# Will this change to a Trainium2 kernel pass its check?

The kernel runs 3 model parts in a row (pythia, gemma, granited) on the 8 cores of one Trainium2 chip. It is written with Tile and Bass and kept as a source tree under src/, which a build step joins into one file. The check builds it, runs it in the instruction-level simulator with the race detector on, and compares the outputs with a reference. The source before the change passes.

## The change

~~~diff
--- a/src/common/columns.py
+++ b/src/common/columns.py
@@ -29,7 +29,7 @@
     def __init__(self, columns, i, f0, width, by_all):
         self.columns, self.i, self.f0, self.width, self.by_all = columns, i, f0, width, by_all
         self.c, self.slot = width // CORES, f0 // CORES
-        self.got, self.every = columns.got[:, i, f0 : f0 + width], columns.output.tile[:, i, f0 : f0 + width]
+        self.got, self.every = columns.got[:, i, f0 : f0 + width], columns.output.tiles[i][:, f0 : f0 + width]
         self.mine = None
     def gather(self):
         columns, c = self.columns, self.c
--- a/src/common/handover.py
+++ b/src/common/handover.py
@@ -2,18 +2,18 @@
 from src.common.names import BF16, CORES
 from src.common.rows import ROWS
 class Output:
-    def __init__(self, layer, tile):
-        self.program, self.nc, self.out, self.tile = layer.program, layer.nc, layer.out, tile
+    def __init__(self, layer, tiles):
+        self.program, self.nc, self.out, self.tiles = layer.program, layer.nc, layer.out, tiles
     @classmethod
-    def place(cls, layer, area, shape):
-        return cls(layer, layer.program.places.place(area, shape, BF16))
+    def place(cls, layer, names, shape):
+        return cls(layer, [layer.program.places.place(name, shape, BF16) for name in names])
     def store(self, where, in_, by_all=False, queue=None):
         cond = {} if by_all else {"cond": self.program.rank_on("sync") < 1}
         return (queue or self.nc.sync).dma_start(out=self.out[where], in_=in_, **cond)
     def own_rows(self, window, out, c, width, key=None):
-        n, x = ROWS, self.tile
-        window.take_own(out, x[:, c, 0 : CORES * width], CORES, lambda rank: [
-            (out[n * b : n * b + n], x[n * rank : n * rank + n, c, b * width : (b + 1) * width]) for b in range(CORES)
+        n, x = ROWS, self.tiles[c]
+        window.take_own(out, x[:, 0 : CORES * width], CORES, lambda rank: [
+            (out[n * b : n * b + n], x[n * rank : n * rank + n, b * width : (b + 1) * width]) for b in range(CORES)
         ], key)
     def own_columns(self, out, rows, width):
         at = bass.ds(self.program.rank_on("gpsimd") * width, width)
--- a/src/gemma/loads.py
+++ b/src/gemma/loads.py
@@ -66,7 +66,7 @@
     yield gains(L)
     for g, tiles in enumerate(GATE_UP):
         for n in range(len(tiles)):
-            yield gate_up(L, g, n, per=5 if g else 1, pace=6)
+            yield gate_up(L, g, n, per=(1, 5, 2)[g], pace=6)
     for late in range(2):
         for n in range(CORES // 2):
             yield w_down(L, late, n)
--- a/src/gemma/plan.py
+++ b/src/gemma/plan.py
@@ -15,7 +15,9 @@
     "tables": area(166.25, 3.25, "p_out", "g_last"),
     "x_rows": area(169.5, 2.25, "p_out", "g_last"),
     "sums": area(171.75, 2.75, "p_out", "r2e"),
-    "w_gu0": area(0, 27, "p_outb", "r0c"),
+    "w_gu0a": area(0, 9, "p_outb", "r0c"),
+    "w_gu0b": area(9, 9, "p_outb", "r0c"),
+    "w_gu0c": area(18, 9, "p_outb", "r0c"),
     "part_o": area(45, 9, "g_attn", "g_late"),
     "xT": area(57.5, 13.5, "g_attn", "g_k"),
     "qT": area(71, 2, "g_attn", "g_o"),
@@ -25,11 +27,12 @@
     "h2T": area(132, 13.5, "g_attn", "r1e"),
     "a_work": area(174.5, 14, "g_attn", "g_last"),
     "q_work": area(193, 4, "g_attn", "g_o"),
-    "junk": area(147.5, 5, "g_attn"),
+    "junk": area(147.5, 5, "g_attn", "g_j"),
     "xT_first": area(188.5, 4.5, "p_out", "g_attn"),
     "small": area(198.5, 8.25, "g_attn", "r2e"),
-    "w_gu1a": area(77.5, 13.5, "g_k", "r1c"),
-    "w_gu1b": area(91, 13.5, "g_o", "r1c"),
+    "w_gu1a": area(77.5, 15, "g_j", "r0e"),
+    "w_gu1b": area(92.5, 4.5, "g_k", "r0e"),
+    "w_gu1c": area(97, 7.5, "g_o", "r0e"),
     "w_gu2a": area(57.5, 13.5, "g_o", "r1e"),
     "w_gu2b": area(104.5, 10.5, "g_o", "r1e"),
     "w_gu2c": area(147.5, 3, "g_o", "r1e"),
@@ -41,19 +44,21 @@
     "w_down01": area(115.5, 10.25, "g_late", "g_d1"),
     "w_down02": area(27, 10.25, "g_late", "g_d2"),
     "w_down03": area(37.25, 10.25, "g_last", "g_d3"),
-    "w_down10": area(77.5, 10.25, "r1d", "r2e"),
+    "w_down10": area(77.5, 10.25, "r1a", "r2e"),
     "w_down11": area(57.5, 10.25, "r2a", "r2e"),
     "w_down12": area(104.5, 10.25, "r2a", "r2e"),
     "w_down13": area(132, 10.25, "r2a", "r2e"),
-    "recv0": area(188.5, 4.5, "g_last", "r2e"),
-    "recv1": area(87.75, 4.5, "r1d", "r2e"),
-    "recv2": area(92.25, 4.5, "r1d", "r2e"),
-    "recv3": area(96.75, 4.5, "r1d", "r2e"),
-    "part": area(193, 4.5, "g_d0", "r2e"),
+    "recv0": area(188.5, 4.5, "g_last", "r0a"),
+    "recv1": area(87.75, 4.5, "r1b", "r2e"),
+    "recv2": area(92.25, 4.5, "r1b", "r2e"),
+    "recv3": area(96.75, 4.5, "r1b", "r2e"),
+    "part0": area(193, 4.5, "g_d0", "r0a"),
+    "part1": area(193, 4.5, "r1e", "r2e"),
     "o_mine": area(174.5, 2.25, "g_d0", "r2e"),
     "work": area(176.75, 3.5, "g_d0", "r2e"),
+    "rows1": area(20, 4.5, "r2c", "r2e"),
     "rows2": area(142.25, 4.5, "r2c", "r2e"),
-    "rows3": area(161.5, 4.5, "r2c", "r2e"),
+    "rows3": area(188.5, 4.5, "r2c", "r2e"),
     "acc": banks(0, 4, "p_out", "g_last"),
     "turned": banks(4, 2, "p_out", "g_last"),
     "short": banks(6, 2, "p_out", "g_last"),
@@ -64,7 +69,8 @@
 for c in range(NCH):
     AREAS[f"recv_o{c}"] = area(27 + 4.5 * c, 4.5, "g_attn", "g_mid" if c < NCH - 1 else "g_late")
 GATE_UP = (
-    ((0, 18, "w_gu0"),), ((0, 9, "w_gu1a"), (9, 18, "w_gu1b")),
+    ((0, 6, "w_gu0a"), (6, 12, "w_gu0b"), (12, 18, "w_gu0c")),
+    ((0, 10, "w_gu1a"), (10, 13, "w_gu1b"), (13, 18, "w_gu1c")),
     ((0, 9, "w_gu2a"), (9, 16, "w_gu2b"), (16, 18, "w_gu2c")),
 )
 SCRATCH = {
@@ -84,7 +90,7 @@
         "h2T0": ("h2T0", [P, 1, CORES, DS]),
         "h2T": ("h2T", [P, NCH - 1, CORES, DS]),
     }, arrivals=3 * NCH, counted=True),
-    "end0": Spec({"recv0": ("recv0", [P, CORES, DS])}, 6, counted=True),
+    "end0": Spec({"recv0": ("recv0", [P, CORES, DS])}, 5, counted=True),
     "end1": Spec({f"recv{c}": (f"recv{c}", [P, CORES, DS]) for c in range(1, NCH)}, 12, counted=True),
 }
 
--- a/src/gemma/qkv.py
+++ b/src/gemma/qkv.py
@@ -6,7 +6,7 @@
 from src.gemma.tables import rotary
 def step_sq(L, c):
     junk = L.scratch("junk", [P, D], BF16)
-    square_sum(L.nc, junk[:], L.x.tile[:, c, 0:D], L.ss_x[:, c : c + 1])
+    square_sum(L.nc, junk[:], L.x.tiles[c][:, 0:D], L.ss_x[:, c : c + 1])
 def step_rs(L, c):
     mean_plus_eps(L.nc, L.r_x[:, c : c + 1], L.ss_x[:, c : c + 1], D, EPS)
 def step_rp(L, c):
@@ -14,7 +14,7 @@
     inverse_root_pool(L.nc, r, r, L.consts.columns[-0.5][:])
 def step_tx(L, c, g):
     tp = L.ps_x[c, g] = L.turned([P, 6, TC])
-    x = L.x.tile[:, c, 0:D].rearrange("t (p k) -> t k p", k=KD)
+    x = L.x.tiles[c][:, 0:D].rearrange("t (p k) -> t k p", k=KD)
     transposes(L.nc, [(tp[:, i, :], x[:, 6 * g + i, :]) for i in range(6)], L.ident[:])
 def step_xe(L, c, g):
     if c not in L.xT:
--- a/src/gemma/stage_attention.py
+++ b/src/gemma/stage_attention.py
@@ -20,30 +20,34 @@
 }
 STEPS = """
 sq0 rs0 rp0 kve0 kvx0 tx10 sq1 tx11 xe10 xe11 tx12 rs1
-xe12 rp1 k1 q0 v1 rq0 qa1 kve1 rk0 kvx1 take_x_rows rows sq2 tx20 tx21 xe20 tx22 q1 xe22 xe21 tq0 tk0 qe0 qa2 ke0
+xe12 rp1 k1 q0 v1 rq0 qa1 kve1 rk0 kvx1 take_x_rows rows sq2 tx20 tx21 xe20 tx22 enter_j q1 xe22 xe21 tq0 tk0 qe0 qa2 ke0
 rq1 s0 k2 th0 mm0 ex0 tx30 sq3 v2 pn0 rs2 xe30 rp2 tp0 tx31 q2 xe31 pe0 rs3 rk1 kve2 a0 tx32
 kvx2 me0 tq1 o00 qe1 o01 od00 o02 oc01 o03 od02 tk1 oc03 o04 ke1 o05 xe32 px00 rp3 o06 oc05 s1
 od06 o07 th1 od04 k3 oc07 mm1 px01 enter_k ex1 v3 pn1 rq2 qa3 kve3 kvx3 add_one_to_gains rk2 tq2 tp1 q3 pe1 qe2 tk2 a1
 ke2 rq3 me1 enter_o s2 o10 th2 o11 ap0 oc11 mm2 od10 ex2 tq3 o12 o13 ya0 od12 qe3 pn2 ts0 oc13 yg0 o14
-o15 ra0 tp2 rk3 rb0 oc15 o16 o17 px10 oc17 x10 pe2 tk3 od14 yc0 a2 od16 me2 tz0 ke3 px11 o20 rc0
-s3 rd0 od20 o21 o22 h0 oc21 o23 th3 o24 th20 mm3 o25 he0 od24 ex3 hx0 pn3 tp3 o26 pe3 od26 oc23
-o27 oc25 a3 oc27 ap1 me3 px21 o30 ya1 o31 oc31 ts1 o32 ra1 yg1 o33 rb1 od22 oc33 x11 px20 o34
+o15 ra0 tp2 rk3 rb0 oc15 o16 o17 warm5 px10 oc17 x10 pe2 tk3 od14 yc0 a2 od16 me2 tz0 ke3 px11 o20 rc0
+s3 rd0 od20 o21 o22 h0 oc21 o23 th3 o24 th20 mm3 o25 warm4 he0 od24 ex3 hx0 pn3 tp3 o26 pe3 od26 oc23
+o27 oc25 a3 oc27 warm4 ap1 me3 px21 o30 ya1 o31 oc31 ts1 o32 ra1 yg1 o33 rb1 od22 oc33 x11 px20 o34
 o35 od30 yc1 od32 tz1 px30 enter_mid w0 load_third rc1 rd1 h1 g0 oc35 th21 u0 he1 hx1 gm0 o36 od36 ap2 ya2 ts2 o37 ra2
 w1 rb2 oc37 od34 yg2 px31 x12 yc2 tz2 enter_late g1 u1 rc2 rd2 h2 gm1 w2 th22 g2 he2 hx2 u2 gm2 w3 g3 u3 gm3
 w4 g4 ap3 enter_last ya3 u4 gm4 ts3 ra3 yg3 rb3 x13 w5 g5 yc3 tz3 u5 gm5 rc3 rd3 h3 w6 g6 th23 he3 hx3 open_end u6 gm6
 early w7 g7 u7 gm7 w8 g8 u8 gm8
 """
+def enter_j(L):
+    L.exchange.settle_key("x_rows")
+    L.arena.enter("g_j")
+    L.loads.until("gate_up10")
 def enter_k(L):
-    L.exchange.settle_key("x_rows")
     L.arena.enter("g_k")
-    L.loads.until("gate_up10")
+    L.loads.until("gate_up11")
 def enter_o(L):
     L.arena.enter("g_o")
-    L.loads.until("gate_up11")
+    for key in ("gate_up12", "gate_up20"):
+        L.loads.until(key)
 def load_third(L):
-    section = L.loads.until("gate_up20")
+    section = L.loads.until("gate_up21")
     L.stream.hold_section(section, L.h2_arrived, "leave the DMA engines to the exchanges of the first chunk")
-    for key in ("gate_up21", "gate_up22", "w_down00"):
+    for key in ("gate_up22", "w_down00"):
         L.loads.until(key)
 def enter_mid(L):
     L.arena.enter("g_mid")
@@ -58,7 +62,7 @@
     L.arena.enter("g_last")
     L.loads.until("w_down03")
 TABLE.update({
-    "enter_k": enter_k, "enter_o": enter_o, "enter_mid": enter_mid, "load_third": load_third, "enter_late": enter_late,
+    "warm": lambda L, n: L.consts.warm_up(L.acc([P, 512]), n), "enter_j": enter_j, "enter_k": enter_k, "enter_o": enter_o, "enter_mid": enter_mid, "load_third": load_third, "enter_late": enter_late,
     "enter_last": enter_last,
 })
 def first_steps(L, y0):
--- a/src/gemma/stage_down.py
+++ b/src/gemma/stage_down.py
@@ -11,7 +11,7 @@
     if b % 2 == 0:
         L.pieces += 1
         L.exchange.settle_key(("part", L.pieces - PARTS))
-        L.part[c, b // 2] = L.pieces, L.place("part", [P, 2, DS], BF16, bufs=PARTS)
+        L.part[c, b // 2] = L.pieces, L.place(f"part{min(c, 1)}", [P, 2, DS], BF16, bufs=PARTS)
     ps = L.acc([P, DS])
     columns = slice(b % 2 * DS, (b % 2 + 1) * DS)
     late, n = min(c, 1), max(c - 1, 0)
@@ -38,22 +38,25 @@
         L.o_mine[:, c, :], L.y2[c][:], r3[:], L.x1[:, c, :], ALU.mult, ALU.add
     )
 def rows_at(L, c):
-    return L.y.tile if c == 0 else L.t[("recv0", "rows2", "rows3")[c - 1]]
+    return L.t[f"rows{c}"] if c else L.y.tiles[0]
 def finish(L, c):
     if c:
-        L.layout.send_to_root(L.end_rows if c > 1 else L.end0, rows_at(L, c)[:], L.o_mine[:, c, :])
+        L.layout.send_to_root(L.end_rows, rows_at(L, c)[:], L.o_mine[:, c, :])
     else:
         L.layout.gather(L.end0, rows_at(L, c), L.o_mine[:, c, :])
 def store(L, c):
     tile = rows_at(L, c)
-    Output(L, tile).store(slice(c * TC, (c + 1) * TC), tile[:].rearrange("t b f -> t (b f)"))
+    Output(L, [tile]).store(slice(c * TC, (c + 1) * TC), tile[:].rearrange("t b f -> t (b f)"))
 def open_first(L):
-    L.y = Output.place(L, "y1", [P, CORES, DS])
-    L.open_window("end0", L.y.tile)
+    L.y = Output.place(L, ["y1"], [P, CORES, DS])
+    L.open_window("end0", *L.y.tiles)
 def begin(L):
     L.beside, L.pieces = "_beside", 0
     L.exchange.settle()
     L.o_mine = L.place("o_mine", [P, NCH, DS], BF16)
+def settle_parts(L):
+    for piece in range(L.pieces - PARTS, L.pieces):
+        L.exchange.settle_key(("part", piece + 1))
 class Beside:
     def __init__(self, L):
         self.L = L
@@ -64,11 +67,11 @@
         step = lambda do: lambda *numbers: do(self.L, *numbers)
         return {
             "D": step(project_down), "X": step(exchange_piece), "S": step(sum_rows), "N": step(row_norm),
-            "F": step(finish), "Y": step(store), "O": step(lambda L: L.open_window("end1")),
+            "F": step(finish), "Y": step(store), "P": step(settle_parts), "O": step(lambda L: L.open_window("end1")),
             "W": step(lambda L, n: L.loads.some(n)), **late_words(step),
         }
     def place(self):
-        return [self.L.tile(f"rows{c}", [P, CORES, DS], BF16, f"rows{c}") for c in (2, 3)]
+        return [self.L.tile(f"rows{c}", [P, CORES, DS], BF16, f"rows{c}") for c in range(1, NCH)]
     def use(self, window):
         self.L.end_rows = window
 
--- a/src/granited/plan.py
+++ b/src/granited/plan.py
@@ -19,18 +19,19 @@
     "g_d3": {0: "q1 27 v0 31"},
     "g_rows": {0: "v1 35 o0 39 o1 43"},
     "r0a": {0: "gu0 150.5"},
-    "r0b": {0: "gu1 115.5 d0 161.5"},
-    "r0c": {0: "gu2 27"},
-    "r0d": {0: "gu3 35 d1 43 d2 0 d3 4", 1: "k0 8 k1 12 kv 16 q0 20"},
-    "r0e": {1: "q1 150.5 v0 154.5 v1 115.5 o0 119.5 o1 27 gu0 31"},
-    "r1a": {1: "gu1 0 gu2 8 d0 161.5 d1 43 d2 39"},
-    "r1b": {1: "gu3 16 d3 150.5"},
-    "r1c": {2: "k0 154.5 k1 115.5"},
-    "r1d": {2: "kv 119.5 q0 27"},
-    "r1e": {2: "q1 31 v0 35 v1 0 o0 4 o1 8 gu0 12"},
-    "r2a": {2: "gu1 39 gu2 150.5 d0 20"},
-    "r2b": {2: "gu3 115.5 d1 27 d2 31"},
-    "r2c": {2: "d3 35"},
+    "r0s": {0: "gu1 188.5"},
+    "r0b": {0: "gu2 115.5 d0 161.5"},
+    "r0c": {0: "gu3 27"},
+    "r0d": {0: "d1 35 d2 39 d3 43", 1: "k0 0 k1 4 kv 8 q0 12 q1 16 v0 20"},
+    "r0e": {1: "v1 150.5 o0 154.5 o1 115.5 gu0 188.5 gu1 27"},
+    "r1a": {1: "gu2 0 gu3 35 d0 43 d1 161.5 d2 119.5"},
+    "r1b": {1: "d3 8", 2: "k0 12 k1 16"},
+    "r1c": {2: "kv 20 q0 150.5"},
+    "r1d": {2: "q1 154.5 v0 115.5"},
+    "r1e": {2: "v1 0 o0 4 o1 27 gu0 35"},
+    "r2a": {2: "gu1 8"},
+    "r2b": {2: "gu2 150.5"},
+    "r2c": {2: "gu3 115.5 d0 16 d1 31 d2 43 d3 161.5"},
 }
 LAST_USE = {"kv": "a", "q": "a", "v": "b", "o": "c", "gu": "d", "d": "e"}
 def pages(stage):
@@ -48,6 +49,6 @@
         yield name, (f"gathered{n}", shape)
 WINDOWS = {
     "gathers0": Spec(dict(gathered(0, "mix xm hid xa")), 11, counted=True),
-    "gathers1": Spec(dict(gathered(1, "last")), 3, counted=True),
+    "gathers1": Spec(dict(gathered(1, "last")), 4, counted=True),
 }
 
--- a/src/granited/stage_decoder.py
+++ b/src/granited/stage_decoder.py
@@ -10,17 +10,17 @@
 LN_EXP, TANH = "natural_log_exp_and_others", "gelu_apprx_tanh_and_others"
 INPUT = (
     "D00 D01 X00 g_d1 L2 D02 D03 X01 g_d2 L2 rope D04 D05 X02 g_d3 L2 D06 D07 X03 g_rows L3 keys0 keys1 keys2 keys3 "
-    "r0a L1 U00 S0 U01 G0 N0 F0 V00 V01 M0 U10 U11 G1 begin first Y0"
+    "r0a L1 U00 S0 U01 G0 N0 F0 P r0s L1 V00 V01 M0 U10 U11 G1 V10 V11 M1 U20 U21 G2 begin first Y0"
 )
 ORDERS = (
-    "kv q score r0b open0 L2 soft V10 turn mix r0c L1 tanh V11 M1 U20 U21 G2 V20 V21 M2 input out "
-    "r0d L8 U30 U31 G3 V30 V31 M3 gate_up silu r0e U40 U41 G4 V40 V41 M4 L6 down send U50 U51 G5 ahead "
-    "next0 next1 next2 next3 V50",
-    "r1a L5 kv q score r1b L2 soft V51 turn mix r1c L2 tanh M5 U60 U61 G6 V60 V61 M6 out r1d L2 W1 O U70 U71 G7 V70 V71 M7 "
-    "gate_up silu r1e U80 U81 G8 V80 V81 M8 L6 down send ahead next0 next1 next2 next3 D10 D11 X10",
-    "r2a W1 L1 kv q score r2b W1 L1 soft D20 turn mix tanh D21 X20 D30 D31 X30 D12 D13 X11 r2c open1 W1 L5 out "
-    "D22 D23 X21 D32 D33 X31 D14 D15 X12 D24 D25 X22 D34 D35 X32 r2d gate_up silu D16 D17 X13 D26 D27 X23 D36 D37 X33 "
-    "r2e down S1 N1 F1 S2 N2 F2 S3 N3 F3 stores_behind Y1 Y2 Y3",
+    "kv q score r0b open0 L2 soft V20 turn mix r0c L1 tanh V21 M2 U30 U31 G3 V30 input out "
+    "r0d L9 V31 M3 U40 U41 G4 V40 V41 M4 gate_up silu r0e L5 U50 U51 G5 V50 V51 M5 down send ahead "
+    "next0 next1 next2 next3 U60",
+    "r1a L5 kv q score r1b W1 L3 O soft V60 turn mix r1c L2 tanh U61 G6 V61 M6 U70 U71 G7 out r1d L2 V70 V71 M7 U80 U81 G8 "
+    "gate_up silu r1e L4 V80 V81 M8 D10 D11 X10 down send ahead next0 next1 next2 next3 D20 D21 X20 D30 D31 X30",
+    "r2a W1 L1 kv q score r2b W1 L1 soft D12 turn mix tanh D13 X11 D22 D23 X21 D32 D33 X31 r2c open1 W1 L5 out "
+    "D14 D15 X12 D24 D25 X22 D34 D35 X32 r2d gate_up silu D16 D17 X13 D26 D27 X23 D36 D37 X33 "
+    "r2e down last S1 N1 F1 S2 N2 F2 S3 N3 F3 stores_behind Y1 Y2 Y3",
 )
 def begin(L, y):
     L.nc.scalar.preload_act_table_set(LN_EXP)
@@ -42,7 +42,7 @@
 def run(L, before):
     alloc_keys(L)
     for l, order in enumerate((INPUT + " " + ORDERS[0], *ORDERS[1:])):
-        names = [f"r{l}{part}" for part in "abcde"] + "g_d1 g_d2 g_d3 g_rows".split()
+        names = [f"r{l}{part}" for part in "abcde"] + "g_d1 g_d2 g_d3 g_rows r0s".split()
         stages = {name: (lambda stage: lambda: L.arena.enter(stage))(name) for name in names}
         run_script(order, {
             **stages, **before.words(), "L": lambda n: L.w.some(n),
@@ -58,17 +58,18 @@
             "tanh": lambda: L.nc.scalar.preload_act_table_set(TANH), "input": lambda: L.residual.load(L.tables.x_own),
             "out": lambda: out(L, l), "gate_up": lambda: gate_up(L, l), "silu": lambda: gather_hid(L, l),
             "ahead": lambda: ahead(L), "down": lambda: down_proj(L, l), "send": lambda: send(L, l),
+            "last": lambda: last(L, L.residual.last(L.y)),
         }, nc=L.nc)
     see_all(L.tc, L.nc.sync, [*L.stream.seen, *L.exchange.seen])
-    finish(L, L.residual.last(L.y))
-def finish(L, res):
+    y = Output(L, [L.t["last"]])
+    y.store(slice(None), y.tiles[0][:].rearrange("b r n -> b (r n)"), by_all=True, queue=L.nc.scalar)
+    L.exchange.settle()
+def last(L, res):
     nc = L.nc
     o = L.small("osb", [B, 128, 2], BF16)
     for t in range(2):
         ps = L.ring("products", [B, 128], BF16)
         transposes(nc, [(ps[:], res[:, 32 * t : 32 * t + 32])], L.ident[:])
         copy_in_turn(nc, t + 1)(o[:, :, t], ps[:])
-    y = Output(L, L.gather("last", o[:].rearrange("b q t -> b (q t)"), "o"))
-    y.store(slice(None), y.tile[:].rearrange("b r n -> b (r n)"), by_all=True, queue=nc.scalar)
-    L.exchange.settle()
+    L.gather("last", o[:].rearrange("b q t -> b (q t)"), "o")
 
--- a/src/granited/tables.py
+++ b/src/granited/tables.py
@@ -51,7 +51,7 @@
         self.sign = sel32[:, _C_SGN:_C_END]
     def take_x(self, y):
         L = self.L
-        self.x_all = y.tile[0:B].rearrange("t b f -> t (b f)")[:, 0:D]
+        self.x_all = y.tiles[0][0:B].rearrange("t b f -> t (b f)")[:, 0:D]
         self.x_own = L.shelf("consts").tile("x_own", [B, 256], BF16)
         y.own_columns(self.x_own[:], self.x_all, 256)
     def rope(self, ps):
--- a/src/pythia/stage_out.py
+++ b/src/pythia/stage_out.py
@@ -6,7 +6,7 @@
 from src.pythia.config import D, HW, MIX_TILES, NT
 from src.pythia.plan import REGIONS, SPLIT
 SCRIPT = (
-    "m0 s0 m1 s1 r0 g0 gain m2 s2 r1 g1 early m3 half s3 r2 g2 m4 s4 r3 g3 m5 s5 r4 g4 m6 s6 r5 g5 m7 s7 r6 g6 m8 s8 m9 s9 "
+    "m0 s0 m1 s1 r0 g0 gain m2 s2 r1 g1 early m3 half s3 r2 g2 m4 load s4 r3 g3 m5 load s5 r4 g4 m6 s6 r5 g5 m7 s7 r6 g6 m8 s8 m9 s9 "
     "tx00 tx01 xe00 xe01 r7 g7 tx02 xe02 k0 r8 v0 r9 g9 qa0"
 )
 def load_residual(L):
@@ -28,8 +28,8 @@
         for t in range(NT)[tiles]:
             nc.gpsimd.tensor_tensor(out=xbs[:, t, :], in0=xs[:, t, :], in1=bias[:], op=ALU.add)
 def begin(L):
-    L.y = Output.place(L, "y0", [P, NT, D])
-    L.open_window("out_window", L.y.tile)
+    L.y = Output.place(L, [f"y0{i}" for i in range(NT)], [P, D])
+    L.open_window("out_window", *L.y.tiles)
     L.columns = Columns(L, L.out_window, REGIONS, L.got, L.xbs, L.y, late=3, by_all=2)
     L.next_bank = 2
 def run(L, others):
--- a/src/schedule.py
+++ b/src/schedule.py
@@ -10,13 +10,15 @@
 from src.pythia import stage_norm as pythia_norm
 from src.pythia import stage_out as pythia_out
 from src.pythia.plan import WINDOWS
-STAGES = "p_norm p_attn p_up p_out p_outb g_attn g_k g_o g_mid g_late g_last g_d0 g_d1 g_d2 g_d3 g_rows".split()
+STAGES = "p_norm p_attn p_up p_out p_outb g_attn g_j g_k g_o g_mid g_late g_last g_d0 g_d1 g_d2 g_d3 g_rows".split()
 STAGES += [f"r{l}{part}" for l in range(3) for part in "abcde"]
+STAGES.insert(STAGES.index("r0b"), "r0s")
 SHARED = {
     "consts": area(206.75, 1, "p_norm", "r2e"),
-    "y0": area(77.5, 20, "p_out", "g_attn"),
     "y1": area(161.5, 4.5, "g_last", "r0a"),
 }
+for i in range(4):
+    SHARED[f"y0{i}"] = area(77.5 + 5 * i, 5, "p_out", "g_attn" if i < 3 else "g_j")
 def half(program, gemma):
     program.arena.enter("p_outb")
     gemma.loads.until("gate_up00")
@@ -34,7 +36,7 @@
     pythia_out.begin(pythia)
     pythia_out.run(pythia, {
         **gemma_attention.first_steps(gemma, pythia.y), "gain": lambda: spread_gain_a(gemma),
-        "early": gemma.build_early, "half": lambda: half(program, gemma),
+        "early": gemma.build_early, "half": lambda: half(program, gemma), "load": lambda: gemma.loads.some(1),
     })
     enter("g_attn")
     gemma_attention.run(gemma, {"early": lambda L: granited.load_early()})
~~~

## Review

The change moves tiles, stages, window counts and script orders. Which files make up src/, and where may areas and windows be defined?

~~~text
$ wc -l src/*
     1 src/NAME
   206 src/build.py
    90 src/common/arena.py
    10 src/common/attention.py
    71 src/common/columns.py
    28 src/common/consts.py
   106 src/common/exchange.py
    20 src/common/handover.py
    17 src/common/names.py
    41 src/common/norms.py
    25 src/common/order.py
    31 src/common/pe.py
    51 src/common/program.py
    21 src/common/relay.py
    38 src/common/rows.py
    73 src/common/stream.py
    12 src/common/sums.py
    21 src/common/weights.py
    53 src/gemma/attention.py
    28 src/gemma/config.py
    31 src/gemma/layer.py
    72 src/gemma/loads.py
    95 src/gemma/oproj.py
    89 src/gemma/plan.py
    65 src/gemma/qkv.py
    73 src/gemma/stage_attention.py
    73 src/gemma/stage_down.py
    40 src/gemma/stage_up.py
    27 src/gemma/tables.py
    72 src/granited/attend.py
    21 src/granited/config.py
    35 src/granited/layer.py
    41 src/granited/loads.py
    50 src/granited/mlp.py
    52 src/granited/plan.py
    76 src/granited/project.py
    46 src/granited/residual.py
    73 src/granited/stage_decoder.py
    76 src/granited/tables.py
    15 src/main.py
    69 src/pythia/attention.py
    32 src/pythia/config.py
    52 src/pythia/loads.py
    33 src/pythia/mlp.py
    52 src/pythia/norm.py
    47 src/pythia/plan.py
    24 src/pythia/qkv.py
    32 src/pythia/stage_attention.py
    90 src/pythia/stage_norm.py
    49 src/pythia/stage_out.py
    43 src/pythia/tables.py
    44 src/schedule.py
  2632 total
~~~

The listing answers which files exist; by their names arena.py, exchange.py and the three plan.py files likely carry memory and windows. How does arena.py place an area and retire it at a stage, and does it check overlaps?

~~~text
$ cat -n src/common/arena.py | sed -n '1,80p'
1	from itertools import combinations
2	from typing import NamedTuple
3	import concourse.bass as bass
4	from src.common.names import F32, P, size_of
5	KB = 1024
6	SBUF_BYTES = 831 * 256
7	BANK = 2048
8	PSUM_BYTES = 8 * BANK
9	DMA_ALIGN = 256
10	class Area(NamedTuple):
11	    start: int
12	    size: int
13	    first: str
14	    last: str
15	    banks: bool = False
16	    def meets(self, other):
17	        return self.start < other.start + other.size and other.start < self.start + self.size
18	def area(start_kb, size_kb, first, last=None):
19	    return Area(int(start_kb * KB), int(size_kb * KB), first, last or first)
20	def banks(start, count, first, last=None):
21	    return Area(start * BANK, count * BANK, first, last or first, banks=True)
22	class Arena:
23	    def __init__(self, tc, stages, plans):
24	        self.tc, self.order = tc, {stage: n for n, stage in enumerate(stages)}
25	        self.areas = {(owner, name): a for owner, plan in plans.items() for name, a in plan.items()}
26	        self.now, self.stage = 0, stages[0]
27	        self.check()
28	    def check(self):
29	        for who, a in self.areas.items():
30	            assert a.start + a.size <= (PSUM_BYTES if a.banks else SBUF_BYTES), f"area {who} ends too high"
31	        sbuf = {who: a for who, a in self.areas.items() if not a.banks}
32	        for (x, a), (y, b) in combinations(sbuf.items(), 2):
33	            together = self.order[a.first] <= self.order[b.last] and self.order[b.first] <= self.order[a.last]
34	            assert not (together and a.meets(b)), (
35	                f"areas {x} and {y} are live together and share bytes; free then: "
36	                + str(self.free(max(a.first, b.first, key=self.order.get)))
37	            )
38	    def free(self, stage):
39	        n, at, gaps = self.order[stage], 0, []
40	        live = [a for a in self.areas.values() if not a.banks and self.order[a.first] <= n <= self.order[a.last]]
41	        for a in sorted(live) + [Area(SBUF_BYTES, 0, stage, stage)]:
42	            if a.start > at:
43	                gaps.append((at / KB, (a.start - at) / KB))
44	            at = max(at, a.start + a.size)
45	        return gaps
46	    def __enter__(self):
47	        self._sb = self.tc.tile_pool(name="arena", bufs=1)
48	        self._ps = self.tc.tile_pool(name="banks", bufs=1, space=bass.MemoryType.PSUM)
49	        self.sb, self.ps = self._sb.__enter__(), self._ps.__enter__()
50	        return self
51	    def __exit__(self, *args):
52	        self._ps.__exit__(*args)
53	        self._sb.__exit__(*args)
54	    def enter(self, stage):
55	        assert self.order[stage] >= self.now, stage
56	        self.now, self.stage = self.order[stage], stage
57	    def tile(self, owner, name, shape, dtype, at, bufs):
58	        a = self.areas[owner, name]
59	        assert self.order[a.first] <= self.now <= self.order[a.last], f"{owner}'s area {name} is not live"
60	        slot = -(-size_of(shape, dtype) // BANK) * BANK if a.banks else size_of(shape, dtype)
61	        assert at + bufs * slot <= a.size, f"{owner}'s area {name} is too small"
62	        place = f"{owner}_{name}_{at}"
63	        pool = self.ps if a.banks else self.sb
64	        return pool.tile(list(shape), dtype, name=place, tag=place, bufs=bufs, offset=a.start + at)
65	class Places:
66	    def __init__(self, arena, owner):
67	        self.arena, self.owner, self.shelves = arena, owner, {}
68	    def place(self, area, shape, dtype, at=0, bufs=1):
69	        assert at % 32 == 0, (area, at)
70	        return self.arena.tile(self.owner, area, shape, dtype, at, bufs)
71	    def bank(self, area, shape=(P, 512), dtype=F32, n=0):
72	        return self.arena.tile(self.owner, area, shape, dtype, n * BANK, 1)
73	    def ring(self, area, shape, dtype=F32):
74	        return self.arena.tile(self.owner, area, shape, dtype, 0, self.arena.areas[self.owner, area].size // BANK)
75	    def shelf(self, area):
76	        if area not in self.shelves:
77	            self.shelves[area] = Shelf(self, area)
78	        return self.shelves[area]
79	class Shelf:
80	    def __init__(self, places, area):
~~~

arena.py lines 28 to 37 assert, for each SBUF pair live in overlapping stages, that they share no bytes, and skip banks. The listing shows exchange.py with 106 lines. How does it count arrivals per window, which semaphores do windows use, and what do settle_key and settle wait for?

~~~text
$ cat -n src/common/exchange.py | sed -n '1,80p'
1	from typing import NamedTuple
2	import concourse.bass as bass
3	from concourse.libnrt import PhysicalAddress, get_dma_mask_from_physical, logical_to_physical_core_id
4	from src.common.names import CORES, ENG, GROUP
5	from src.common.order import no_dep
6	GATHER = "R p f -> S p R f"
7	SCATTER = "R p S f -> S p R f"
8	RING = 64
9	IN_FLIGHT = 6
10	DMA_ENGINES = 16
11	class Spec(NamedTuple):
12	    buffers: dict
13	    arrivals: int
14	    counted: bool = False
15	    @property
16	    def slots(self):
17	        return self.arrivals + (IN_FLIGHT if self.counted else 0)
18	class Exchange:
19	    def __init__(self, tc):
20	        self.tc, self.nc = tc, tc.nc
21	        self.sent = []
22	        self.seen = []
23	        self.windows = 0
24	    def open(self, name, buffers, slots, counted=False):
25	        self.windows += 1
26	        return Window(self, name, buffers, slots, counted)
27	    def settle(self, left=0):
28	        while len(self.sent) > left:
29	            self.wait_sent(0)
30	    def settle_key(self, key):
31	        for i in reversed(range(len(self.sent))):
32	            if self.sent[i][4] == key:
33	                self.wait_sent(i)
34	    def wait_sent(self, i):
35	        window, slot, n, source, _ = self.sent.pop(i)
36	        window.cc.wait_inc(slot, n, acquire_for_writing=[source], block_collective=True)
37	        window.free_sent.append(slot)
38	class Window:
39	    def __init__(self, exchange, name, buffers, slots, counted):
40	        self.exchange, self.counted = exchange, counted
41	        every = [b[:] for b in buffers]
42	        sems = RING if exchange.windows == 1 else slots
43	        with exchange.tc.collective(replica_groups=GROUP, sems=sems, shared_outs=every, stream=name) as cc:
44	            cc.wait_entry_barrier(synchronizes=every)
45	        self.cc, self.free, self.free_sent = cc, list(cc.sems)[-slots:], []
46	    def slot(self):
47	        return self.free.pop(0)
48	    def sent_slot(self):
49	        if not self.counted:
50	            return None
51	        self.exchange.settle(IN_FLIGHT - 1)
52	        return self.free_sent.pop() if self.free_sent else self.slot()
53	    def gather(self, out, in_, pattern, key=None, **sizes):
54	        self._broadcast("repeat", out, in_, pattern, key, sizes)
55	    def scatter(self, out, in_, pattern, key=None, **sizes):
56	        self._broadcast("rearrange", out, in_, pattern, key, sizes)
57	    def _broadcast(self, form, out, in_, pattern, key, sizes):
58	        sent, recv = self.sent_slot(), self.slot()
59	        inc = self.cc.remote_dma_broadcast_einops(
60	            out, in_, remote_sem=recv, local_sem=sent, sizes=sizes or None, **{form: pattern}
61	        )
62	        self.exchange.seen.append(self.cc.wait_inc(recv, inc, acquire=[out]).ins)
63	        if self.counted:
64	            n = self.exchange.nc.gpsimd.remote_dma_broadcast_local_sem_inc
65	            self.exchange.sent.append((self, sent, n, in_, key))
66	        else:
67	            self.exchange.seen.append(self.cc.last_trigger.ins)
68	    def send(self, moves_of, engines, out, source, arrivals, key=None):
69	        sent, recv = self.sent_slot(), self.slot()
70	        ends = set()
71	        for arm in self.exchange.tc.SwitchCoreId([ENG.Pool], n=128):
72	            rank = arm.logical % CORES
73	            moves = moves_of(rank)
74	            self.cc.remote_dma_fused(transfers_to(arm, moves, recv.sem, engines), local_sem=sent)
75	            ends.add(len(moves) * engines)
76	            if arrivals(rank):
77	                self.cc.wait_inc(recv, arrivals(rank), acquire=[out])
78	        (end,) = ends
79	        self.exchange.sent.append((self, sent, end, source, key))
80	    def to_pair(self, halves, mine):
~~~

exchange.py shows each broadcast taking a slot from a fixed list. What do the steps project_down and exchange_piece and the Beside class in stage_down.py do around the part tiles and the end0 window?

~~~text
$ cat -n src/gemma/stage_down.py | sed -n '1,73p'
1	from src.common.handover import Output
2	from src.common.names import ALU, BF16, CORES, F32, P
3	from src.common.norms import square_sum
4	from src.common.pe import accumulate, copy_in_turn
5	from src.gemma.config import DS, MJ, NCH, TC
6	from src.gemma.oproj import power, row_mean, row_sum
7	from src.gemma.stage_up import late_words
8	PARTS = 4
9	def project_down(L, c, b):
10	    nc = L.nc
11	    if b % 2 == 0:
12	        L.pieces += 1
13	        L.exchange.settle_key(("part", L.pieces - PARTS))
14	        L.part[c, b // 2] = L.pieces, L.place("part", [P, 2, DS], BF16, bufs=PARTS)
15	    ps = L.acc([P, DS])
16	    columns = slice(b % 2 * DS, (b % 2 + 1) * DS)
17	    late, n = min(c, 1), max(c - 1, 0)
18	    accumulate(nc, ps[:], [(L.hid[late][:, k, n, :], L.w_down[late, b // 2][:, k, columns]) for k in range(MJ)])
19	    copy_in_turn(nc, b)(L.part[c, b // 2][1][:, b % 2, :], ps[:])
20	def exchange_piece(L, c, n):
21	    number, part = L.part[c, n]
22	    L.layout.scatter(L.end1 if c else L.end0, L.t[f"recv{c}"][:, 2 * n : 2 * n + 2, :], part[:], ("part", number))
23	def sum_rows(L, c):
24	    nc = L.nc
25	    L.ps_y2[c] = L.short([P, DS])
26	    L.layout.add_parts(L.ps_y2[c], L.t[f"recv{c}"])
27	    L.st_mine[2, c] = L.shelf("work").tile("ss2", [P, 1], F32, bufs=2)
28	    squares = L.shelf("work").tile("squares", [P, DS], BF16, bufs=2)
29	    square_sum(nc, squares[:], L.ps_y2[c][:], L.st_mine[2, c][:])
30	    L.y2[c] = L.shelf("work").tile("y2", [P, DS], F32, bufs=2)
31	    nc.vector.tensor_tensor(L.y2[c][:], L.ps_y2[c][:], L.gains[:, 2, :], ALU.mult)
32	def row_norm(L, c):
33	    total = row_sum(L, L.st_mine[2, c])
34	    r3 = L.shelf("work").tile("r3", [P, 1], F32, bufs=2)
35	    row_mean(L, r3, total)
36	    power(L, r3)
37	    L.nc.vector.scalar_tensor_tensor(
38	        L.o_mine[:, c, :], L.y2[c][:], r3[:], L.x1[:, c, :], ALU.mult, ALU.add
39	    )
40	def rows_at(L, c):
41	    return L.y.tile if c == 0 else L.t[("recv0", "rows2", "rows3")[c - 1]]
42	def finish(L, c):
43	    if c:
44	        L.layout.send_to_root(L.end_rows if c > 1 else L.end0, rows_at(L, c)[:], L.o_mine[:, c, :])
45	    else:
46	        L.layout.gather(L.end0, rows_at(L, c), L.o_mine[:, c, :])
47	def store(L, c):
48	    tile = rows_at(L, c)
49	    Output(L, tile).store(slice(c * TC, (c + 1) * TC), tile[:].rearrange("t b f -> t (b f)"))
50	def open_first(L):
51	    L.y = Output.place(L, "y1", [P, CORES, DS])
52	    L.open_window("end0", L.y.tile)
53	def begin(L):
54	    L.beside, L.pieces = "_beside", 0
55	    L.exchange.settle()
56	    L.o_mine = L.place("o_mine", [P, NCH, DS], BF16)
57	class Beside:
58	    def __init__(self, L):
59	        self.L = L
60	    @property
61	    def y(self):
62	        return self.L.y
63	    def words(self):
64	        step = lambda do: lambda *numbers: do(self.L, *numbers)
65	        return {
66	            "D": step(project_down), "X": step(exchange_piece), "S": step(sum_rows), "N": step(row_norm),
67	            "F": step(finish), "Y": step(store), "O": step(lambda L: L.open_window("end1")),
68	            "W": step(lambda L, n: L.loads.some(n)), **late_words(step),
69	        }
70	    def place(self):
71	        return [self.L.tile(f"rows{c}", [P, CORES, DS], BF16, f"rows{c}") for c in (2, 3)]
72	    def use(self, window):
73	        self.L.end_rows = window
~~~

The change replaces many page offsets in granited/plan.py. What sizes do its areas have, and how do pages() and gathered() turn the strings into areas?

~~~text
$ cat -n src/granited/plan.py | sed -n '1,52p'
1	from src.common.arena import area, banks
2	from src.common.exchange import Spec
3	from src.common.names import CORES, P
4	from src.granited.config import B
5	AREAS = {
6	    "gathered0": area(166.25, 5, "r0b", "r2e"),
7	    "gathered1": area(0, 4, "r2c", "r2e"),
8	    "table32": area(76.25, 0.75, "g_mid", "r2e"),
9	    "consts": area(71, 5.25, "g_mid", "r2e"),
10	    "kt": area(180.25, 8.25, "g_d0", "r2a"),
11	    "small": area(123.5, 8.5, "r0a", "r2e"),
12	    "products": banks(4, 4, "g_d0", "r2e"),
13	    "keys": banks(4, 4, "g_d0", "r2e"),
14	    "warming": banks(0, 1, "r1a", "r2e"),
15	}
16	PAGES = {
17	    "g_d1": {0: "k0 150.5 k1 154.5"},
18	    "g_d2": {0: "kv 115.5 q0 119.5"},
19	    "g_d3": {0: "q1 27 v0 31"},
20	    "g_rows": {0: "v1 35 o0 39 o1 43"},
21	    "r0a": {0: "gu0 150.5"},
22	    "r0b": {0: "gu1 115.5 d0 161.5"},
23	    "r0c": {0: "gu2 27"},
24	    "r0d": {0: "gu3 35 d1 43 d2 0 d3 4", 1: "k0 8 k1 12 kv 16 q0 20"},
25	    "r0e": {1: "q1 150.5 v0 154.5 v1 115.5 o0 119.5 o1 27 gu0 31"},
26	    "r1a": {1: "gu1 0 gu2 8 d0 161.5 d1 43 d2 39"},
27	    "r1b": {1: "gu3 16 d3 150.5"},
28	    "r1c": {2: "k0 154.5 k1 115.5"},
29	    "r1d": {2: "kv 119.5 q0 27"},
30	    "r1e": {2: "q1 31 v0 35 v1 0 o0 4 o1 8 gu0 12"},
31	    "r2a": {2: "gu1 39 gu2 150.5 d0 20"},
32	    "r2b": {2: "gu3 115.5 d1 27 d2 31"},
33	    "r2c": {2: "d3 35"},
34	}
35	LAST_USE = {"kv": "a", "q": "a", "v": "b", "o": "c", "gu": "d", "d": "e"}
36	def pages(stage):
37	    for l, words in PAGES[stage].items():
38	        words = words.split()
39	        yield from ((l, key, float(at)) for key, at in zip(words[::2], words[1::2]))
40	for stage in PAGES:
41	    for l, key, at in pages(stage):
42	        tag = key.rstrip("0123456789")
43	        last = (f"r{l - 1}e" if l else "g_rows") if tag == "k" else f"r{l}{LAST_USE[tag]}"
44	        AREAS[f"{key}_{l}"] = area(at, 8 if tag == "gu" else 4, stage, last)
45	def gathered(n, names):
46	    for name in names.split():
47	        shape = [B, CORES, 256] if name == "last" else [P, CORES, 4 * B if name == "hid" else 2 * B]
48	        yield name, (f"gathered{n}", shape)
49	WINDOWS = {
50	    "gathers0": Spec(dict(gathered(0, "mix xm hid xa")), 11, counted=True),
51	    "gathers1": Spec(dict(gathered(1, "last")), 3, counted=True),
52	}
~~~

The change alters many areas of gemma/plan.py. Which areas remain unchanged around the changed ones, and with what stages and sizes?

~~~text
$ cat -n src/gemma/plan.py | sed -n '1,80p'
1	from src.common.arena import area, banks
2	from src.common.exchange import Spec
3	from src.common.names import CORES, P
4	from src.gemma.config import DS, NCH, TC
5	AREAS = {
6	    "w_k": area(97.5, 4.5, "p_out", "g_k"),
7	    "w_v": area(102, 4.5, "p_out", "g_k"),
8	    "w_q": area(106.5, 9, "p_out", "g_k"),
9	    "w_o": area(115.5, 9, "p_out", "g_mid"),
10	    "rotary": area(124.5, 2, "p_out", "g_mid"),
11	    "gain_row": area(152.5, 4.5, "p_out", "g_attn"),
12	    "gain_a": area(157, 4.5, "p_out", "g_k"),
13	    "kv_all": area(161.5, 4, "p_out", "g_o"),
14	    "mask": area(165.5, 0.75, "p_out", "g_o"),
15	    "tables": area(166.25, 3.25, "p_out", "g_last"),
16	    "x_rows": area(169.5, 2.25, "p_out", "g_last"),
17	    "sums": area(171.75, 2.75, "p_out", "r2e"),
18	    "w_gu0": area(0, 27, "p_outb", "r0c"),
19	    "part_o": area(45, 9, "g_attn", "g_late"),
20	    "xT": area(57.5, 13.5, "g_attn", "g_k"),
21	    "qT": area(71, 2, "g_attn", "g_o"),
22	    "kT": area(73, 2, "g_attn", "g_o"),
23	    "kv_mine": area(75, 2, "g_attn", "g_o"),
24	    "h2T0": area(127.5, 4.5, "g_attn", "g_last"),
25	    "h2T": area(132, 13.5, "g_attn", "r1e"),
26	    "a_work": area(174.5, 14, "g_attn", "g_last"),
27	    "q_work": area(193, 4, "g_attn", "g_o"),
28	    "junk": area(147.5, 5, "g_attn"),
29	    "xT_first": area(188.5, 4.5, "p_out", "g_attn"),
30	    "small": area(198.5, 8.25, "g_attn", "r2e"),
31	    "w_gu1a": area(77.5, 13.5, "g_k", "r1c"),
32	    "w_gu1b": area(91, 13.5, "g_o", "r1c"),
33	    "w_gu2a": area(57.5, 13.5, "g_o", "r1e"),
34	    "w_gu2b": area(104.5, 10.5, "g_o", "r1e"),
35	    "w_gu2c": area(147.5, 3, "g_o", "r1e"),
36	    "act0": area(145.5, 1, "g_mid", "g_last"),
37	    "act1": area(145.5, 1.5, "g_rows", "r1e"),
38	    "hid0": area(54.25, 2.25, "g_mid", "g_d3"),
39	    "hid1": area(47.5, 6.75, "g_rows", "r2e"),
40	    "w_down00": area(150.5, 10.25, "g_o", "g_d0"),
41	    "w_down01": area(115.5, 10.25, "g_late", "g_d1"),
42	    "w_down02": area(27, 10.25, "g_late", "g_d2"),
43	    "w_down03": area(37.25, 10.25, "g_last", "g_d3"),
44	    "w_down10": area(77.5, 10.25, "r1d", "r2e"),
45	    "w_down11": area(57.5, 10.25, "r2a", "r2e"),
46	    "w_down12": area(104.5, 10.25, "r2a", "r2e"),
47	    "w_down13": area(132, 10.25, "r2a", "r2e"),
48	    "recv0": area(188.5, 4.5, "g_last", "r2e"),
49	    "recv1": area(87.75, 4.5, "r1d", "r2e"),
50	    "recv2": area(92.25, 4.5, "r1d", "r2e"),
51	    "recv3": area(96.75, 4.5, "r1d", "r2e"),
52	    "part": area(193, 4.5, "g_d0", "r2e"),
53	    "o_mine": area(174.5, 2.25, "g_d0", "r2e"),
54	    "work": area(176.75, 3.5, "g_d0", "r2e"),
55	    "rows2": area(142.25, 4.5, "r2c", "r2e"),
56	    "rows3": area(161.5, 4.5, "r2c", "r2e"),
57	    "acc": banks(0, 4, "p_out", "g_last"),
58	    "turned": banks(4, 2, "p_out", "g_last"),
59	    "short": banks(6, 2, "p_out", "g_last"),
60	    "acc_beside": banks(0, 2, "g_d0", "r2e"),
61	    "turned_beside": banks(2, 1, "g_d0", "r2e"),
62	    "short_beside": banks(3, 1, "g_d0", "r2e"),
63	}
64	for c in range(NCH):
65	    AREAS[f"recv_o{c}"] = area(27 + 4.5 * c, 4.5, "g_attn", "g_mid" if c < NCH - 1 else "g_late")
66	GATE_UP = (
67	    ((0, 18, "w_gu0"),), ((0, 9, "w_gu1a"), (9, 18, "w_gu1b")),
68	    ((0, 9, "w_gu2a"), (9, 16, "w_gu2b"), (16, 18, "w_gu2c")),
69	)
70	SCRATCH = {
71	    "junk": {"junk": 1}, "q_work": {"by_cos": 1, "by_sin": 1, "rotated": 4},
72	    "a_work": {
73	        "s": 2, "prob": 2, "probT": 2, "mix_mine": 2, "yg": 2, "junk_y": 1, "h2": 1, "h2_left": 1, "x1t": 3,
74	        "neg_max": 3, "sums": 3, "inv": 3, "st": 4, "su": 4, "r1": 4, "r2": 4,
75	    },
76	}
77	WINDOWS = {
78	    "pair": Spec({
79	        "kv_all": ("kv_all", [P, NCH, 2, 2, TC]),
80	        "x_rows": ("x_rows", [P, NCH, DS]),
~~~

Before the change end0 carries scatter steps, one gather and the send to the root of chunk 1; gathers1 holds last, and the pages have last uses. Hazards to decide: bytes of recv0, part0, y0 and pages; slot counts; the new warm steps taking an acc bank. What does oproj.py hold in acc banks?

~~~text
$ cat -n src/gemma/oproj.py | sed -n '1,80p'
1	from src.common.exchange import GATHER
2	from src.common.names import ALU, BF16, CORES, F32, P
3	from src.common.norms import inverse_root_pool, mean_plus_eps, square_sum
4	from src.common.pe import accumulate, product, transposes
5	from src.common.rows import ROWS
6	from src.gemma.config import D, DS, EPS
7	def step_o(L, c, b):
8	    ps = L.ps_y[c, b] = L.acc([P, DS])
9	    accumulate(L.nc, ps[:], [
10	        (L.mix_mine[c][:, half, :], L.w_o[half][:, b * DS : (b + 1) * DS]) for half in range(2)
11	    ])
12	def o_part(L, c):
13	    if c not in L.part_o:
14	        L.exchange.settle_key(("part_o", c - 2))
15	        L.part_o[c] = L.place("part_o", [P, CORES, DS], BF16, bufs=2)
16	    return L.part_o[c]
17	def step_od(L, c, b):
18	    L.nc.vector.tensor_copy(o_part(L, c)[:, b, :], L.ps_y[c, b][:])
19	def step_oc(L, c, b):
20	    L.nc.scalar.copy(o_part(L, c)[:, b, :], L.ps_y[c, b][:])
21	def step_px(L, c, half):
22	    blocks = slice(4 * half, 4 * half + 4)
23	    L.layout.scatter(L.rows, L.t[f"recv_o{c}"][:, blocks, :], L.part_o[c][:, blocks, :], ("part_o", c))
24	def row_sum(L, sums):
25	    total = L.turned([P, 1], F32)
26	    L.layout.row_sums(total, sums)
27	    return total
28	def row_mean(L, r, total):
29	    mean_plus_eps(L.nc, r[:], total[:], D, EPS)
30	def power(L, r):
31	    inverse_root_pool(L.nc, r[:], r[:], L.consts.columns[-0.5][:])
32	def step_ap(L, c):
33	    L.ps_sum[c] = L.short([P, DS])
34	    L.layout.add_parts(L.ps_sum[c], L.t[f"recv_o{c}"])
35	def step_ya(L, c):
36	    L.st_mine[0, c] = L.scratch("st", [P, 1], F32)
37	    junk = L.scratch("junk_y", [P, DS], BF16)
38	    square_sum(L.nc, junk[:], L.ps_sum[c][:], L.st_mine[0, c][:])
39	def step_yg(L, c):
40	    L.yg[c] = L.scratch("yg", [P, DS], F32)
41	    L.nc.vector.tensor_tensor(L.yg[c][:], L.ps_sum[c][:], L.gains[:, 0, :], ALU.mult)
42	def step_ts(L, c):
43	    L.total[0, c] = row_sum(L, L.st_mine[0, c])
44	def step_ra(L, c):
45	    L.r1[c] = L.scratch("r1", [P, 1], F32)
46	    row_mean(L, L.r1[c], L.total[0, c])
47	def step_rb(L, c):
48	    power(L, L.r1[c])
49	def step_x1(L, c):
50	    L.nc.vector.scalar_tensor_tensor(
51	        L.x1[:, c, :], L.yg[c][:], L.r1[c][:], L.x_rows[:, c, :], ALU.mult, ALU.add
52	    )
53	def step_yc(L, c):
54	    L.st_mine[1, c] = L.scratch("su", [P, 1], F32)
55	    junk = L.scratch("junk_y", [P, DS], BF16)
56	    square_sum(L.nc, junk[:], L.x1[:, c, :], L.st_mine[1, c][:])
57	def step_tz(L, c):
58	    L.total[1, c] = row_sum(L, L.st_mine[1, c])
59	def step_rc(L, c):
60	    L.r2[c] = L.scratch("r2", [P, 1], F32)
61	    row_mean(L, L.r2[c], L.total[1, c])
62	def step_rd(L, c):
63	    power(L, L.r2[c])
64	def step_h(L, c):
65	    L.h2[c] = L.scratch("h2", [P, DS], BF16)
66	    L.nc.vector.scalar_tensor_tensor(
67	        L.h2[c][:], L.x1[:, c, :], L.r2[c][:], L.gains[:, 1, :], ALU.mult, ALU.mult
68	    )
69	    L.h2_left[c] = L.scratch("h2_left", [P, 2, CORES, ROWS], BF16)
70	    left = L.h2[c][:, 2 * P :].rearrange("p (m o f) -> p m o f", m=2, o=1)
71	    own = L.layout.own_block[:].rearrange("p (m b f) -> p m b f", m=1, f=1)
72	    shape = [P, 2, CORES, ROWS]
73	    L.nc.vector.tensor_tensor(
74	        L.h2_left[c][:], left.to_broadcast(shape), own.to_broadcast(shape), ALU.mult
75	    )
76	def step_th2(L, c):
77	    tp = L.ps_h[c] = L.turned([P, 2, P])
78	    transposes(L.nc, [(tp[:, j, :], L.h2[c][:, j * P : (j + 1) * P]) for j in range(2)], L.ident[:])
79	    left = L.ps_left[c] = L.short([P, 2, ROWS])
80	    for m in range(2):
~~~

oproj.py lines 7 to 80 show step_o taking an acc bank that od or oc reads later, while ap takes a short bank and th2 a turned and a short one. What does consts.py write in warm_up and with which operands?

~~~text
$ cat -n src/common/consts.py | sed -n '1,28p'
1	from src.common.names import ALU, BF16, F32, P
2	class Consts:
3	    def __init__(self, places, nc):
4	        shelf, self.nc = places.shelf("consts"), nc
5	        self.columns = {}
6	        for value in (1e-5, -0.5):
7	            self.columns[value] = shelf.tile(f"column{len(self.columns)}", [P, 1], F32)
8	            nc.vector.memset(self.columns[value][:], value)
9	        self.zeros = shelf.tile("zeros", [P, P], BF16)
10	        nc.vector.memset(self.zeros[:], 0.0)
11	        self.ones = shelf.tile("ones", [P, P], BF16)
12	        nc.vector.memset(self.ones[:], 1.0)
13	        self.ident = shelf.tile("ident", [P, P], BF16)
14	        nc.gpsimd.memset(self.ident[:], 0.0)
15	        nc.gpsimd.affine_select(
16	            out=self.ident[:], in_=self.ident[:], compare_op=ALU.not_equal, fill=1.0, base=0,
17	            pattern=[[-1, P]], channel_multiplier=1,
18	        )
19	    def warm_up(self, bank, n):
20	        z = self.zeros[:].unsqueeze(1).to_broadcast([P, 4, P])
21	        for _ in range(n):
22	            self.nc.tensor.matmul(bank[:], lhsT=self.zeros[:], rhs=z, start=True, stop=True)
23	def triangle(nc, out, fill, ahead=False):
24	    n = out.shape[-1]
25	    nc.gpsimd.affine_select(
26	        out=out, in_=out, compare_op=ALU.is_ge, fill=fill, base=-1 if ahead else 0,
27	        pattern=[[1 if ahead else -1, n]], channel_multiplier=-1 if ahead else 1,
28	    )
~~~

The changed script shows o22, o23, o24 and o25 all unread by od or oc where the new warm4 after o25 takes another bank of the four of acc. Where do the docs tell when a tile slot is freed, and what happens if a new tile needs a slot whose old tile is read later in the program?

~~~text
$ grep -rnE '[Dd]eadlock|bufs|slot' docs
(library or docs, not printed)
~~~

The grep pointed to the Tile page 02-tile.md with a section on waits. The slot rule itself was not shown. Where in 02-tile.md is slot release described?

~~~text
$ grep -rnE 'slot|deadlock|Deadlock|release|rotat' docs/trainium-docs/programming-models/02-tile.md
(library or docs, not printed)
~~~

02-tile.md lines 246 to 247 show a release per tile behind all its accessors and slots taken from a free pool; line 206 says that a written order stops the compile if an instruction needs a slot that only a later one of its own engine frees. od24 after warm4 is on vector. acc_beside has two banks, and which steps of stage_up.py hold them?

~~~text
$ cat -n src/gemma/stage_up.py | sed -n '1,40p'
1	from src.common.names import ACTF, ALU, BF16, CORES, P
2	from src.common.pe import accumulate
3	from src.gemma.config import JG, KD, MJ, NCH, TC
4	from src.gemma.oproj import h2_tile
5	CHUNKS = (1, NCH - 1)
6	ACT_BUFS = (4, 2)
7	def weight(L, j, k, m):
8	    g, i = divmod(j, JG)
9	    tile, n = L.w_gu[g][k]
10	    return tile[:, n, m, :].rearrange("p (f i) -> p i f", i=JG)[:, i, :]
11	def project(L, late, j, m, first=0, end=KD):
12	    if (late, j, m) not in L.ps_u:
13	        L.ps_u[late, j, m] = L.acc([P, CHUNKS[late], TC])
14	    ps = L.ps_u[late, j, m][:].rearrange("p c (s i) -> p c s i", s=CORES)
15	    pairs = [(weight(L, j, k, m), h2_tile(L, k, late)) for k in range(first, end)]
16	    accumulate(L.nc, ps, pairs, start=(first == 0), stop=(end == KD))
17	def gelu(L, late, j):
18	    L.act[late, j] = L.place(f"act{late}", [P, CHUNKS[late], TC], BF16, bufs=ACT_BUFS[late])
19	    L.nc.scalar.activation(L.act[late, j][:], L.ps_u[late, j, 0][:], ACTF.Gelu_apprx_tanh)
20	def multiply_up(L, late, j):
21	    if late not in L.hid:
22	        L.hid[late] = L.place(f"hid{late}", [P, MJ, CHUNKS[late], TC], BF16)
23	    L.nc.vector.tensor_tensor(L.hid[late][:, j], L.act[late, j][:], L.ps_u[late, j, 1][:], ALU.mult)
24	def step_w(L, j):
25	    if j == 0:
26	        project(L, 0, j, 0, end=1)
27	        L.h2_arrived = L.nc.tensor.nop()
28	    project(L, 0, j, 0, first=(j == 0))
29	def step_u(L, j):
30	    project(L, 0, j, 1)
31	def step_g(L, j):
32	    gelu(L, 0, j)
33	def step_gm(L, j):
34	    multiply_up(L, 0, j)
35	def late_words(step):
36	    half = lambda m: lambda L, j, h: project(L, 1, j, m, h * KD // 2, (h + 1) * KD // 2)
37	    return {
38	        "U": step(half(0)), "V": step(half(1)), "G": step(lambda L, j: gelu(L, 1, j)),
39	        "M": step(lambda L, j: multiply_up(L, 1, j)),
40	    }
~~~

stage_up.py shows each U or V pair holding one bank until G or M, so at most two of acc_beside are open in the new order. Line 206 of 02-tile.md concerns manual schedules. Is the kernel in a manual schedule, and how does x_rows get its key and window?

~~~text
$ grep -rnE 'manual_schedule|take_own|own_rows|settle\(|own_columns|TileContext|"pair"|"last"|by_all' src
src/main.py:14:    with Program(tc, ins, outs, STAGES, PLANS) as program, tc.manual_schedule():
src/pythia/stage_out.py:33:    L.columns = Columns(L, L.out_window, REGIONS, L.got, L.xbs, L.y, late=3, by_all=2)
src/gemma/layer.py:29:        self.open_window("pair")
src/gemma/tables.py:25:        L.x.own_rows(L.pair, L.x_rows[:, c, :], c, DS, "x_rows")
src/gemma/plan.py:78:    "pair": Spec({
src/gemma/stage_down.py:55:    L.exchange.settle()
src/common/handover.py:10:    def store(self, where, in_, by_all=False, queue=None):
src/common/handover.py:11:        cond = {} if by_all else {"cond": self.program.rank_on("sync") < 1}
src/common/handover.py:13:    def own_rows(self, window, out, c, width, key=None):
src/common/handover.py:15:        window.take_own(out, x[:, c, 0 : CORES * width], CORES, lambda rank: [
src/common/handover.py:18:    def own_columns(self, out, rows, width):
src/common/columns.py:6:    def __init__(self, layer, window, plan, got, residual, output, late, by_all):
src/common/columns.py:13:            region = Region(self, i, f0, sum(split) * CORES, n >= len(plan) - by_all)
src/common/columns.py:29:    def __init__(self, columns, i, f0, width, by_all):
src/common/columns.py:30:        self.columns, self.i, self.f0, self.width, self.by_all = columns, i, f0, width, by_all
src/common/columns.py:38:        columns.window.behind_arrival(columns.output.store(where, self.every, self.by_all))
src/common/exchange.py:27:    def settle(self, left=0):
src/common/exchange.py:51:        self.exchange.settle(IN_FLIGHT - 1)
src/common/exchange.py:84:    def take_own(self, out, source, parts, parts_of, key=None):
src/granited/tables.py:56:        y.own_columns(self.x_own[:], self.x_all, 256)
src/granited/plan.py:47:        shape = [B, CORES, 256] if name == "last" else [P, CORES, 4 * B if name == "hid" else 2 * B]
src/granited/plan.py:51:    "gathers1": Spec(dict(gathered(1, "last")), 3, counted=True),
src/granited/stage_decoder.py:71:    y = Output(L, L.gather("last", o[:].rearrange("b q t -> b (q t)"), "o"))
src/granited/stage_decoder.py:72:    y.store(slice(None), y.tile[:].rearrange("b r n -> b (r n)"), by_all=True, queue=nc.scalar)
src/granited/stage_decoder.py:73:    L.exchange.settle()
~~~

main.py line 14 puts the kernel in a manual schedule, and tables.py line 25 sends x_rows through pair with its key. The open question is the outcome of the check; the warm4 after o25 weighs most.

## Verdict

1. Bytes: arena.py lines 28 to 37 refuse overlap of live SBUF areas. Worked through, the new pages fit: gu1_0 (188.5 to 196.5 KB) follows recv0 and part0, rows1 (20 to 24.5) follows kv_2, part1 follows gu0_1.
2. Sends from part0: P settles pieces 1 to 4 before r0s loads over them; S0 has read recv0 by then.
3. y0: sq0 to sq2, the tx steps of chunks 1 and 2 and take_x_rows stand before enter_j, which settles x_rows; sq3 and tx30 to tx32 read y03 before enter_k.
4. Slots: end0 needs 4 scatters and 1 gather, 5; gathers1 needs last and 3 sends, 4. Both get 6 more for sends.
5. Loads: the L counts 1, 1, 2, 1, 9, 5, 5, 3, 2, 2, 4, 1, 1, 5 match PAGES from r0a on. Four W1 give w_down10 to w_down13 before their D steps.
6. Beside: U and V pairs and D hold at most two acc_beside banks.
7. Greatest risk: warm4 after o25 asks for a fifth acc bank while o22 to o25 are unread. od24 frees one on vector. No later PE instruction is needed, so line 206 gives no cycle. warm5 finds o14, o16, o17 and one free bank.
8. Not read: Tile's Rust allocator. A pass is likely.

Forecast: passes.

## The check

~~~text
tile_stack_pythia_gemma_granited.py: 50 modules, 2494 lines
Relative error of output 0 in the simulator: 3.907e-03
Relative error of output 1 in the simulator: 6.517e-03
Relative error of output 2 in the simulator: 7.707e-03
1 passed
~~~

## What the pass rests on

The check passed, with relative errors of 0.0039, 0.0065 and 0.0077. The safety of the early load at 188.5 KB rests likely on word P, which settles the sends out of part0. How does the line with this word read in the changed tree?

~~~text
$ grep -rnE 'r0a L1 U00| "P": step|def settle_parts|"r0s"' src
src/schedule.py:15:STAGES.insert(STAGES.index("r0b"), "r0s")
src/gemma/stage_down.py:57:def settle_parts(L):
src/gemma/stage_down.py:70:            "F": step(finish), "Y": step(store), "P": step(settle_parts), "O": step(lambda L: L.open_window("end1")),
src/granited/plan.py:22:    "r0s": {0: "gu1 188.5"},
src/granited/stage_decoder.py:13:    "r0a L1 U00 S0 U01 G0 N0 F0 P r0s L1 V00 V01 M0 U10 U11 G1 V10 V11 M1 U20 U21 G2 begin first Y0"
~~~

Line 13 of stage_decoder.py shows P once, right before r0s. The wait in exchange.py line 36 names the source in acquire_for_writing. What does the library say about a local source written before this acquire?

~~~text
$ grep -rnE acquire_for_writing lib/concourse/tile.py
(library or docs, not printed)
~~~

The grep pointed to lib/concourse/tile.py lines 629 to 801: for a send with local_sem=, a wait_inc on its slot that names the source in acquire_for_writing holds this core's later writes of the source until the send has read it; the issue-order token does not imply this. Does the detector report the load of gu1_0 over part0 once P no longer places that wait ahead of it?

Word P settles the sends of pieces 1 to 4 before stage r0s. Each settle is a wait on the local semaphore with the piece in acquire_for_writing, so a later write of these bytes stands behind the outgoing reads. gu1_0 covers 188.5 to 196.5 KB and part0 starts at 193 KB. Without P the load on the sync queue is placed while these sends are unsettled, and nothing orders its write after their reads of part0. The race detector should report a data race between a remote send and this load.

~~~diff
--- a/src/granited/stage_decoder.py
+++ b/src/granited/stage_decoder.py
@@ -10,7 +10,7 @@
 LN_EXP, TANH = "natural_log_exp_and_others", "gelu_apprx_tanh_and_others"
 INPUT = (
     "D00 D01 X00 g_d1 L2 D02 D03 X01 g_d2 L2 rope D04 D05 X02 g_d3 L2 D06 D07 X03 g_rows L3 keys0 keys1 keys2 keys3 "
-    "r0a L1 U00 S0 U01 G0 N0 F0 P r0s L1 V00 V01 M0 U10 U11 G1 V10 V11 M1 U20 U21 G2 begin first Y0"
+    "r0a L1 U00 S0 U01 G0 N0 F0 r0s L1 V00 V01 M0 U10 U11 G1 V10 V11 M1 U20 U21 G2 begin first Y0"
 )
 ORDERS = (
     "kv q score r0b open0 L2 soft V20 turn mix r0c L1 tanh V21 M2 U30 U31 G3 V30 input out "
~~~

The build should succeed, and the run should stop with a RaceCondition between the load of gu1_0 on the sync queue and an outgoing transfer that reads a piece of part0 at 193 KB or above.

~~~text
tile_stack_pythia_gemma_granited.py: 50 modules, 2494 lines
E   concourse.bass_interp.DeadlockException: Deadlock detected!
E   Tile granited_gu1_0_0_6291 (needed by I-9610, InstRemoteWaitInc from src/common/stream.py:22) is waiting for a slot of tag 'granited_gu1_0_0' (without tag= or offset=, a tile's tag is its name) of pool 'arena' (bufs=1); live tiles on the bytes of that tag's free slots: gemma_part0_0_6055, gemma_part0_0_6097.
E   If tiles on the same bytes must be live at the same time, give one of them other bytes, for example with offset= or a larger ring window.
Core 0 deadlocked waiting for tile slot granited_gu1_0_0_6291 (space=SB, bytes=1048576, tag=Some("granited_gu1_0_0_arena_95")) in I-9610
(cores stuck: [0]; every core's waits and its program are in check.log)
1 failed
~~~

## Why

In src/granited/stage_decoder.py, word P stands before r0s and its L1. P runs settle_parts, which waits on the local semaphores of the sends from part0 still unsettled. gu1_0 (188.5 to 196.5 KB) then takes bytes of part0, which starts at 193 KB. The changed kernel passed. Without P, the build deadlocked: gu1_0 waited for a slot while two part0 tiles were live on its bytes. The runs do not isolate the y0 tiles, the slot counts or warm4.

The forecast for the version without P slipped in holding that nothing ordered the load behind the sends. Tile's scheduler held gu1_0 for the live part0 tiles, so the build failed and no core ran.

In the versions that passed, sends from gemma's down-projection part tiles were settled before the written placement of a tile that reused their bytes; with that settle removed before gu1_0, the build failed.

Read before the verdict: src/common/arena.py:1-80, src/common/exchange.py:1-80, src/gemma/stage_down.py:1-73, src/granited/plan.py:1-52, src/gemma/plan.py:1-80, src/gemma/oproj.py:1-80, src/common/consts.py:1-28, src/gemma/stage_up.py:1-40.
